# Will this change to a Trainium2 kernel pass its check?

The kernel runs 3 model parts in a row (aimv2, helium, llama1b) on the 8 cores of one Trainium2 chip. It is written with Tile and Bass and kept as a source tree under src/, which a build step joins into one file. The check builds it, runs it in the instruction-level simulator with the race detector on, and compares the outputs with a reference. The source before the change passes.

## The change

~~~diff
--- a/src/aimv2/ffn.py
+++ b/src/aimv2/ffn.py
@@ -1,8 +1,10 @@
+from functools import partial
 from src.aimv2.config import D, EPS, HC, KD, KH, ROOT, rows_of
 from src.aimv2.plan import DOWN, GATE, HIDT, SUMS, UP
 from src.common.dims import ACT, ALU, BF16, F32, P, cols
 from src.common.exchange import SCATTER
 from src.common.matmul import accumulate
+from src.common.pipeline import Job
 from src.common.message import root_of_squares
 from src.common.transpose import copy_out
 def root(kit, t):
@@ -37,12 +39,13 @@
     copy_out(kit, hidT[:, :full, :], bank[:, :full, :], "dve")
     copy_out(kit, hidT[: rows_of(full), full, :], bank[: rows_of(full), full, :], "act")
 def down(kit, t):
-    arena = kit.arena
+    arena, jobs = kit.arena, []
     hidT, w, part = arena("a.hidT", t), arena("a.w_d"), arena("a.part", t)
-    for half in range(2):
-        out = arena.bank(DOWN, [P, D // 2], F32)
+    for half, engine in enumerate(("dve", "act")):
+        bank, out = arena.bank(DOWN, [P, D // 2], F32), part[:, half * 4 : half * 4 + 4, :]
         pairs = [(hidT[: rows_of(f), f, :], w[: rows_of(f), f, cols(half, D // 2)]) for f in range(KH)]
-        accumulate(kit, out[:], pairs)
-        copy_out(kit, part[:, half * 4 : half * 4 + 4, :], out[:].rearrange("p (r c) -> p r c", c=P), "act" if half else "dve")
+        full = bank[:].rearrange("p (r c) -> p r c", c=P)
+        jobs.append(Job(bank, bank[:], pairs).to(engine, partial(copy_out, kit, out, full, engine), part))
+    kit.pipelines.run("down", jobs)
     kit.exchange.send(arena("a.part_all", t)[:], part[:], SCATTER)
 
--- a/src/aimv2/outproj.py
+++ b/src/aimv2/outproj.py
@@ -3,7 +3,7 @@
 from src.common.columns import column
 from src.common.dims import ACT, F32, P
 from src.common.exchange import SPREAD
-from src.common.matmul import accumulate
+from src.common.pipeline import Job
 from src.common.message import send_squares
 from src.common.transpose import copy_out
 def project(kit, t):
@@ -11,11 +11,13 @@
     mix, w, msg = arena("a.mix_all", t), arena("a.w_o"), arena("a.x1_msg", t)
     bank = arena.bank(OUT, [P, P], F32)
     pairs = [(arena("a.xr")[:, t, :], kit.const.eye[:])]
-    accumulate(kit, bank[:], pairs + [(w[:, k, :], mix[:, k, :]) for k in range(KD)])
-    kit.nc.scalar.activation(msg[:], bank[:], ACT.Copy, scale=column(kit, "aimv2_g_m"))
+    job = Job(bank, bank[:], pairs + [(w[:, k, :], mix[:, k, :]) for k in range(KD)])
+    sq, x1, scalar = arena("a.sq", t), arena("a.x1", t), kit.nc.scalar
+    job.to("act", lambda: scalar.activation(msg[:], bank[:], ACT.Copy, scale=column(kit, "aimv2_g_m")), msg)
+    job.to("act", lambda: scalar.activation(sq[:], bank[:], ACT.Square), sq)
+    job.to("dve", lambda: copy_out(kit, x1[:], bank[:], "dve"), x1)
+    kit.pipelines.run("project", [job])
     kit.exchange.send(arena("a.x1_all", t)[:], msg[:], SPREAD)
-    kit.nc.scalar.activation(arena("a.sq", t)[:], bank[:], ACT.Square)
-    copy_out(kit, arena("a.x1", t)[:], bank[:], "dve")
 def sums(kit, t):
     send_squares(kit, kit.arena("a.sq", t), kit.arena("a.sums", t), kit.arena("a.x1_sums", t), SUMS)
 
--- a/src/aimv2/qkv.py
+++ b/src/aimv2/qkv.py
@@ -2,14 +2,16 @@
 from src.aimv2.plan import QK, V
 from src.common.dims import F32, P, cols
 from src.common.matmul import accumulate
+from src.common.pipeline import Job
 from src.common.transpose import copy_out
 QUERY, KEY, VALUE = 0, 1, 2
 HALF = T // 2
 def query_key(kit, which, half):
     arena, part = kit.arena, cols(half, HALF)
     w, hT, bank = arena("a.w_qkv"), arena("a.hT"), arena.bank(QK, [P, HALF], F32)
-    accumulate(kit, bank[:], [(w[:, k, which, :], hT[:, k, part]) for k in range(KD)])
-    copy_out(kit, arena("a.kT" if which else "a.qT")[:, part], bank[:], "act")
+    out = arena("a.kT" if which else "a.qT")
+    job = Job(bank, bank[:], [(w[:, k, which, :], hT[:, k, part]) for k in range(KD)])
+    kit.pipelines.run("qk", [job.to("act", lambda: copy_out(kit, out[:, part], bank[:], "act"), out)])
 def values(kit, half):
     arena, n = kit.arena, TILES // 2
     w, hT, bank = arena("a.w_qkv"), arena("a.hT"), arena.bank(V, [P, n, P], F32)
--- a/src/common/kit.py
+++ b/src/common/kit.py
@@ -9,6 +9,7 @@
     const: object = None
     exchange: object = None
     stream: object = None
+    pipelines: object = None
     core: object = None
     last_matmul: object = None
     notes: dict = field(default_factory=dict)
--- a/src/common/order.py
+++ b/src/common/order.py
@@ -5,5 +5,6 @@
     return tc.manual_schedule(engines=ALL)
 def wait_for(tc, section, earlier):
     why = mybir.DependencyInfo(mybir.DependencyClass.Sync, mybir.DependencyReason.DATA)
-    tc.add_manual_dep(section, earlier.ins.name, why, reason="queue policy")
+    name = earlier.name if hasattr(earlier, "name") else earlier.ins.name
+    tc.add_manual_dep(section, name, why, reason="queue policy")
 
--- /dev/null
+++ b/src/common/pipeline.py
@@ -0,0 +1,38 @@
+from src.common.matmul import accumulate
+SETS = 6
+ENGINES = ("pe", "act", "dve")
+class Job:
+    def __init__(self, bank, view, pairs):
+        self.bank, self.view, self.pairs, self.out = bank, view, list(pairs), []
+    def to(self, engine, issue, written):
+        self.out.append((engine, issue, written))
+        return self
+class Pipelines:
+    def __init__(self, kit):
+        self.kit, self.used = kit, 0
+        self.sets = [[kit.tc.alloc_semaphore(f"pipe_{e}{i}") for e in ENGINES] for i in range(SETS)]
+    def run(self, name, jobs):
+        kit = self.kit
+        sems = dict(zip(ENGINES, self.sets[self.used % SETS]))
+        self.used += 1
+        counts, tiles = dict.fromkeys(ENGINES, 0), {e: [] for e in ENGINES}
+        queues, done = {"act": kit.nc.scalar, "dve": kit.nc.vector}, {}
+        with kit.tc.tile_critical(name=f"{name}{self.used}", done=done) as section:
+            for job in jobs:
+                accumulate(kit, job.view, job.pairs)
+                kit.last_matmul.then_inc(sems["pe"], 1)
+                counts["pe"] += 1
+                tiles["pe"] += [job.bank[:]] + [kit.arena.tile_of(ap)[:] for pair in job.pairs for ap in pair]
+                for engine, issue, written in job.out:
+                    if not counts[engine] or tiles[engine][-1] is not job:
+                        queues[engine].wait_ge(sems["pe"], counts["pe"])
+                    issue().then_inc(sems[engine], 1)
+                    counts[engine] += 1
+                    tiles[engine] += [job.bank[:], written[:], job]
+            for e in ENGINES:
+                if counts[e]:
+                    done[sems[e], counts[e]] = unique(ap for ap in tiles[e] if not isinstance(ap, Job))
+        kit.last_matmul = section
+def unique(aps):
+    return list({ap.tensor.name: ap for ap in aps}.values())
+
--- a/src/common/transpose.py
+++ b/src/common/transpose.py
@@ -4,7 +4,6 @@
         kit.last_matmul = kit.nc.tensor.transpose(bank[: block.free_size(), i, :rows], block, kit.const.eye[:rows, :rows])
 def copy_out(kit, out, in_, engine):
     if engine == "act":
-        kit.nc.scalar.copy(out, in_)
-    else:
-        kit.nc.vector.tensor_copy(out, in_)
+        return kit.nc.scalar.copy(out, in_)
+    return kit.nc.vector.tensor_copy(out, in_)
 
--- a/src/helium/outproj.py
+++ b/src/helium/outproj.py
@@ -1,5 +1,5 @@
 from src.common.dims import CORES, F32, P
-from src.common.matmul import accumulate
+from src.common.pipeline import Job
 from src.common.transpose import copy_out
 from src.helium.config import HEADS, Y, source
 from src.helium.plan import OUT
@@ -10,8 +10,8 @@
     both = kit.const.eye[:].unsqueeze(1).to_broadcast([P, 2, P])
     pairs = [(arena("a.y_msg", source(i))[:], both)]
     pairs += [(mix[:, r, h, :], w[:, r * HEADS + h, :, :]) for r in range(CORES) for h in range(HEADS)]
-    accumulate(kit, bank[:], pairs)
-    copy_out(kit, y[:], bank[:], "act")
+    job = Job(bank, bank[:], pairs).to("act", lambda: copy_out(kit, y[:], bank[:], "act"), y)
+    kit.pipelines.run("project", [job])
 def send(kit, i):
     slots = [kit.arena("h.y_all", i)[:, r] for r in range(CORES)]
     kit.exchange.send_home(slots, kit.arena("h.y", i)[:])
--- a/src/main.py
+++ b/src/main.py
@@ -9,6 +9,7 @@
 from src.common.dims import CORES
 from src.common.exchange import open_exchange
 from src.common.kit import Kit
+from src.common.pipeline import Pipelines
 from src.common.stream import Stream
 from src.helium import config as h_config
 from src.helium import plan as h_plan
@@ -29,6 +30,6 @@
                 nc.vector.memset(t[:], 0.0)
         received = [t for b in RECEIVED for t in arena.all_of(b.name)]
         kit.exchange = stack.enter_context(open_exchange(tc, received, len(received) + CORES))
-        kit.stream = Stream(kit, LOADS)
+        kit.stream, kit.pipelines = Stream(kit, LOADS), Pipelines(kit)
         schedule.run(kit, ORDER)
 
~~~

## Review

The change moves several matmul groups and their copies into manually synchronised sections with six reused semaphore sets. This look asks which files make up src/ before the memory, semaphores and orders are followed.

~~~text
$ wc -l src/*
    1 src/NAME
   26 src/aimv2/attend.py
   19 src/aimv2/config.py
   47 src/aimv2/ffn.py
   16 src/aimv2/fold.py
   26 src/aimv2/loads.py
   20 src/aimv2/norm_in.py
   20 src/aimv2/outproj.py
   11 src/aimv2/output.py
   49 src/aimv2/plan.py
   18 src/aimv2/qkv.py
  206 src/build.py
   19 src/chunks.py
   77 src/common/arena.py
   44 src/common/columns.py
   41 src/common/consts.py
   13 src/common/dims.py
   55 src/common/exchange.py
   14 src/common/kit.py
    4 src/common/matmul.py
   16 src/common/message.py
   10 src/common/norm.py
    8 src/common/order.py
   10 src/common/rope.py
   11 src/common/softmax.py
   25 src/common/stream.py
    9 src/common/transpose.py
    9 src/common/warm.py
   32 src/helium/attend.py
   16 src/helium/config.py
   12 src/helium/fold.py
   16 src/helium/loads.py
   21 src/helium/outproj.py
   35 src/helium/plan.py
   31 src/helium/qkv.py
   12 src/llama1b/cache.py
   18 src/llama1b/config.py
   18 src/llama1b/loads.py
   24 src/llama1b/mix.py
   29 src/llama1b/outproj.py
   42 src/llama1b/plan.py
   54 src/llama1b/qkv.py
   37 src/llama1b/scores.py
   33 src/main.py
   38 src/order.py
    7 src/schedule.py
   92 src/steps.py
 1391 total
~~~

The listing shows a small tree with arena.py, exchange.py, matmul.py and order.py under src/common. This look asks how arena.py places tiles and PSUM banks, and whether it has the tile_of method that the new pipeline.py uses.

~~~text
$ cat -n src/common/arena.py | sed -n '1,77p'
1	from typing import NamedTuple
2	from src.common.dims import BANK, P, PSUM, SIZE
3	LIMIT = 190 * 1024
4	START, END = "start", "end"
5	class Buffer(NamedTuple):
6	    name: str
7	    shape: tuple
8	    dtype: object
9	    born: str
10	    dies: str
11	    count: int = 1
12	    rows: int = P
13	    shared: bool = False
14	    @property
15	    def bytes(self):
16	        n = SIZE[self.dtype]
17	        for d in self.shape:
18	            n *= d
19	        return -(-n // 32) * 32
20	    def life(self, index, order):
21	        def places(steps):
22	            if steps in (START, END):
23	                return [-1 if steps == START else len(order)]
24	            if steps.startswith("load:"):
25	                return loading(*map(int, steps.split(":")[1:]), order)
26	            every = self.count == 1 or self.shared
27	            mine = [i for i, s in enumerate(order) if s[0] in steps.split() and (every or s[1] == index)]
28	            assert mine, f"{self.name}: no step {steps} {index}"
29	            return mine
30	        return min(places(self.born)), max(places(self.dies))
31	def loading(first, end, order):
32	    places, done = [], 0
33	    for i, step in enumerate(order):
34	        if step[0] == "load":
35	            if done < end and done + step[1] > first:
36	                places.append(i)
37	            done += step[1]
38	    return places
39	def lay_out(buffers, order):
40	    placed, offsets = [], {}
41	    todo = [(b, i, *b.life(i, order)) for b in buffers for i in range(b.count)]
42	    todo.sort(key=lambda x: (x[2] - x[3], -x[0].bytes))
43	    for b, i, lo, hi in todo:
44	        assert lo <= hi, (b.name, i)
45	        start = 0
46	        for s, e in sorted((s, e) for s, e, l, h in placed if l <= hi and lo <= h):
47	            if start + b.bytes <= s:
48	                break
49	            start = max(start, e)
50	        placed.append((start, start + b.bytes, lo, hi))
51	        offsets[b.name, i] = start
52	    return offsets, max(e for _, e, _, _ in placed)
53	class Arena:
54	    def __init__(self, tc, stack, buffers, order):
55	        names = [b.name for b in buffers]
56	        assert len(set(names)) == len(names), "two buffers share a name"
57	        self.buffers = {b.name: b for b in buffers}
58	        self.offsets, top = lay_out(buffers, order)
59	        assert top <= LIMIT, f"the plan needs {top} bytes of SBUF"
60	        self.sbuf = stack.enter_context(tc.tile_pool(name="arena", bufs=1))
61	        self.psum = stack.enter_context(tc.tile_pool(name="banks", bufs=1, space=PSUM))
62	        self.tiles, self.turn = {}, {}
63	    def __call__(self, name, index=0):
64	        if (name, index) not in self.tiles:
65	            b = self.buffers[name]
66	            assert index < b.count, (name, index)
67	            label = name.replace(".", "_") + f"_{index}"
68	            self.tiles[name, index] = self.sbuf.tile([b.rows, *b.shape], b.dtype, name=label, offset=self.offsets[name, index])
69	        return self.tiles[name, index]
70	    def all_of(self, name):
71	        return [self(name, i) for i in range(self.buffers[name].count)]
72	    def tile_of(self, view):
73	        return next(t for t in self.tiles.values() if t[:].tensor.name == view.tensor.name)
74	    def bank(self, ring, shape, dtype):
75	        turn = self.turn[ring] = self.turn.get(ring, -1) + 1
76	        index = ring[turn % len(ring)]
77	        return self.psum.tile(list(shape), dtype, name=f"bank{index}", offset=index * BANK)
~~~

arena.py lines 72 to 73 define tile_of, which searches arena tiles by tensor name; banks are fresh PSUM tiles at fixed offsets (lines 74 to 77). This look asks whether kit.const.eye is an arena tile, so that tile_of finds it.

~~~text
$ cat -n src/common/consts.py | sed -n '1,41p'
1	from src.common.arena import END, START, Buffer
2	from src.common.dims import ALU, BF16, F32, P
3	MASKED = -(2.0**100)
4	ZEROED = ("eye", "causal", "pick", "pairs", "turn64", "lower", "upper")
5	BUFFERS = [
6	    Buffer("c.eye", (P,), BF16, START, END),
7	    Buffer("c.ones", (P,), BF16, START, END),
8	    Buffer("c.ones32", (P,), F32, START, END, rows=16),
9	    Buffer("c.minus_half", (16,), F32, START, END),
10	    Buffer("c.causal", (P,), BF16, START, END),
11	    Buffer("c.pick", (16,), BF16, START, END),
12	    Buffer("c.pairs", (8, 16), BF16, START, END),
13	    Buffer("c.turn64", (P,), BF16, START, END),
14	    Buffer("c.lower", (P,), BF16, START, END),
15	    Buffer("c.upper", (P,), BF16, START, END),
16	]
17	class Consts:
18	    def __init__(self, kit):
19	        nc, arena = kit.nc, kit.arena
20	        self.nc = nc
21	        for b in BUFFERS:
22	            setattr(self, b.name[2:], arena(b.name))
23	        nc.vector.memset(self.minus_half[:], -0.5)
24	        for t in (self.ones, self.ones32):
25	            nc.vector.memset(t[:], 1.0)
26	        nc.vector.memset(arena("c.nothing")[:], 0.0)
27	        for name in ZEROED:
28	            nc.vector.memset(getattr(self, name)[:], 0.0)
29	        self.mark(self.eye[:], [[-1, P]], 0)
30	    def rest(self):
31	        self.mark(self.causal[:], [[-1, P]], 0, compare=ALU.is_ge, fill=MASKED)
32	        self.mark(self.pick[:], [[-2, 16]], -1)
33	        self.mark(self.pairs[:64], [[-2, 8], [1, 16]], 0, step=0)
34	        self.mark(self.pairs[64:], [[-2, 8], [1, 16]], -1, step=0)
35	        halves = self.turn64[:].rearrange("p (b two i) -> p b two i", two=2, i=32)
36	        self.mark(halves[:, :, 0], [[-64, 2], [-1, 32]], -32, fill=-1.0)
37	        self.mark(halves[:, :, 1], [[-64, 2], [-1, 32]], 0)
38	        for t, base in ((self.lower, 0), (self.upper, -64)):
39	            self.mark(t[:].rearrange("p (b i) -> p b i", i=64), [[0, 2], [-1, 64]], base)
40	    def mark(self, out, pattern, base, step=1, compare=ALU.not_equal, fill=1.0):
41	        self.nc.gpsimd.affine_select(out=out, in_=out, compare_op=compare, fill=fill, base=base, pattern=pattern, channel_multiplier=step)
~~~

The change relies on tile_critical with several semaphores in done, reused over sections. This look asks which pages in docs/ speak of sections with done and of reusing a semaphore in several sections.

~~~text
$ grep -rnE 'done=|tile_critical' docs
(library or docs, not printed)
~~~

The grep pointed to 02-tile.md lines 118 to 160. This look asks what the page says of entry waits, done counts, semaphore sharing and left-out accesses.

~~~text
$ cat -n docs/trainium-docs/programming-models/02-tile.md | sed -n '114,170p'
(library or docs, not printed)
~~~

The grep pointed to 02-tile.md lines 312 to 330 for exceptions of Sync dependencies and section bodies. This look asks which hardware and PE conditions the kernel must keep itself inside a section body.

~~~text
$ cat -n docs/trainium-docs/programming-models/02-tile.md | sed -n '300,340p'
(library or docs, not printed)
~~~

The arena places banks from a ring per purpose. The down diff takes two DOWN banks ahead of one section. This look asks which banks DOWN holds in the aimv2 plan.

~~~text
$ cat -n src/aimv2/plan.py | sed -n '1,49p'
1	from src.aimv2.config import HC, KD, KH, T, TILES
2	from src.common.arena import END, START, Buffer
3	from src.common.dims import BF16, CORES, F32, P
4	RECEIVED = [
5	    Buffer("a.mix_all", (KD, P), BF16, START, "a.project", TILES),
6	    Buffer("a.x1_all", (KD, P), BF16, START, "a.gate a.up", TILES),
7	    Buffer("a.x1_sums", (2 * P,), BF16, START, "a.root_x1", TILES, rows=CORES),
8	    Buffer("a.part_all", (CORES, P), BF16, START, "a.fold", TILES),
9	    Buffer("a.y_all", (KD, P), BF16, START, END, TILES),
10	    Buffer("a.y_sums", (2 * P,), BF16, START, END, TILES, rows=CORES),
11	]
12	BUFFERS = RECEIVED + [
13	    Buffer("a.x", (KD * P,), BF16, START, "a.scale", TILES),
14	    Buffer("a.xr", (TILES, P), BF16, START, "a.project"),
15	    Buffer("a.stats", (2,), F32, "a.squares", "a.scale", TILES),
16	    Buffer("a.xn", (KD * P,), BF16, "a.squares", "a.turn", TILES),
17	    Buffer("a.hT", (KD, T), BF16, "a.turn", "a.query_key a.values"),
18	    Buffer("a.w_qkv", (KD, 3, P), BF16, START, "a.query_key a.values"),
19	    Buffer("a.w_o", (KD, P), BF16, START, "a.project"),
20	    Buffer("a.w_g", (KD, HC), BF16, START, "a.gate"),
21	    Buffer("a.w_u", (KD, HC), BF16, START, "a.up"),
22	    Buffer("a.w_d", (KH, KD * P), BF16, START, "a.down"),
23	    Buffer("a.qT", (T,), BF16, "a.query_key", "a.scores"),
24	    Buffer("a.kT", (T,), BF16, "a.query_key", "a.scores"),
25	    Buffer("a.v", (TILES, P), BF16, "a.values", "a.mix"),
26	    Buffer("a.soft", (4,), F32, "a.scores", "a.norm", TILES),
27	    Buffer("a.p", (T,), BF16, "a.scores", "a.turn_p", TILES),
28	    Buffer("a.pT", (TILES, P), BF16, "a.turn_p", "a.mix", TILES),
29	    Buffer("a.mix", (P,), BF16, "a.mix", END, TILES),
30	    Buffer("a.x1", (P,), F32, "a.project", "a.fold", TILES),
31	    Buffer("a.x1_msg", (P,), BF16, "a.project", END, TILES),
32	    Buffer("a.sq", (P,), BF16, "a.project", "a.sums_x1", TILES),
33	    Buffer("a.sums", (2 * P,), BF16, "a.sums_x1", END, TILES, rows=1),
34	    Buffer("a.sq_y", (P,), BF16, "a.fold", "a.sums_y a.fold", TILES, shared=True),
35	    Buffer("a.sums2", (2 * P,), BF16, "a.sums_y", END, TILES, rows=1, shared=True),
36	    Buffer("a.rms", (3,), F32, "a.root_x1", "a.finish", TILES),
37	    Buffer("a.tanh", (HC,), F32, "a.activate", "a.activate", TILES),
38	    Buffer("a.gate", (HC,), F32, "a.activate", "a.finish", TILES),
39	    Buffer("a.hid", (HC,), BF16, "a.finish", "a.turn_hid", TILES),
40	    Buffer("a.hidT", (KH, P), BF16, "a.turn_hid", "a.down", TILES),
41	    Buffer("a.part", (CORES, P), BF16, "a.down", END, TILES),
42	    Buffer("a.y_msg", (P,), BF16, "a.fold", END, TILES),
43	    Buffer("a.y_rows", (KD * P,), BF16, "a.rows", END, TILES),
44	]
45	IN, QK, V = (0, 1), (3, 4), (5, 2)
46	SCORE, PT, MIX = (6, 7), (0, 1), (5, 2)
47	OUT, SUMS = (0, 1), (7,)
48	GATE, UP, HIDT, DOWN = (3, 4), (5, 6), (7,), (0, 1)
49	FOLD, ROWS = (2,), (0, 1)
~~~

The docs gave a bank collision rule for a PE write beside a DVE read, and the section of project now reads one bank from ACT and DVE with no order. This look asks what the docs and their memory pages say of two engines reading one PSUM bank.

~~~text
$ grep -rnE 'same.bank|collision|same PSUM bank' docs
(library or docs, not printed)
~~~

The docs grep pointed to 02-psum.md lines 183 to 189. This look asks whether ACT and DVE reads of one bank in one section, as in project, count as a collision, and whether the simulator reports it.

~~~text
$ cat -n docs/trainium-docs/memories/02-psum.md | sed -n '181,212p'
(library or docs, not printed)
~~~

02-psum.md lines 187 to 206 say that an unordered ACT read and DVE read of one bank and quadrant conflict, and that the detector reports them. This look asks where the library stubs define the bank collision.

~~~text
$ grep -rnE 'class BassInstruction|class TileCriticalGuard|def then_inc|PSUM_COLLISION|bank.collision|bank_collision' lib/concourse
(library or docs, not printed)
~~~

The last grep pointed to race_detector.pyi line 48. This look asks which access pairs the detector counts there.

~~~text
$ cat -n lib/concourse/race_detector.pyi | sed -n '30,80p'
(library or docs, not printed)
~~~

race_detector.pyi counts unordered ACT and DVE reads of one PSUM bank quadrant as a conflict, a kind of race. In project, ACT and DVE both read bank.

## Verdict

1. The change puts matmuls and copies of query_key, the project functions of aimv2 and helium, and down into tile_critical bodies with done=. In such a body Tile adds no waits between instructions (02-tile.md line 118).
2. Heaviest risk: in aimv2 project, scalar.activation reads bank for msg and sq, and the copy into x1 on DVE reads the same bank. In pipeline.py each engine waits for sems["pe"] at 1; neither waits for the other. Before, outside a section, Tile serialised the accesses that different engines made to one bank within one tensor (02-tile.md line 303). 02-psum.md lines 187 to 206 and race_detector.pyi lines 44 to 49 count unordered reads by two engines in one bank and quadrant as PsumBankConflict, a RaceCondition. The tile is [P, P], so both engines touch the same quadrants. This likely fires.
3. In down, DOWN is (0, 1): DVE reads one bank and ACT the other, each after its own pe count. This is closed for collisions.
4. Set reuse: values count from entry, and an increment waits for the previous section's count (line 157). Set reuse is closed.
5. tile_of: eye is the arena tile c.eye, and the other operands in aimv2's outproj.py come from arena. tile_of is closed there.
6. Result: the race detector likely stops the run at the first project.

Forecast: data race.

## The check

~~~text
tile_stack_aimv2_helium_llama1b.py: 46 modules, 1278 lines
E   concourse.bass_interp.WorkerRaceCondition: Worker process crashed during simulation: 1 (exit code 1), 2 (exit code 1), 3 (exit code 1), 4 (exit code 1), 5 (exit code 1), 6 (exit code 1), 7 (exit code 1), 8 (exit code 1)
E   Worker 1 raised bass_rust.PsumBankConflict: PSUM bank conflict (core 0): DVE READ(bank1_614) and the earlier Activation READ(bank1_614) both use PSUM bank 1, partitions 0-31, and nothing orders them: the earlier instruction is Activation instruction #25 and engine DVE is only synchronized with Activation instructions through #23. Two engines may not access one 2048-byte PSUM bank within the same 32-partition quadrant at the same time, reads included and whether or not their bytes overlap (here partitions 0-127 on Activation and 0-127 on DVE): the bank is one single-ported RAM per partition and the hardware does not arbitrate. On trn2 the NEFF runs to completion and NRT reports TRAINIUM_NC_ERROR_TYPE_PSUM_COLLISION (NRT_EXEC_COMPLETED_WITH_ERR, code 1004), a colliding read can return corrupted data and a colliding Activation or DVE write is mostly dropped; measured for every pairing of a PE write, an Activation read or write and a DVE read or write in one block, clean across quadrants and across banks. Order the two with a semaphore wait, or put them on different banks. (neuron-cc
E   Prior Instruction I-629 : ACT Activation wait:S[DMAHW1_88]>=16 out=[dt.bfloat16@a_x1_msg_1_613_set:[[128, 128], [1, 128]]] in=[dt.float32@bank1_614_set:[[128, 128], [1, 128]], 0, dt.float32@g_columns1_0_607_set:[[3, 128], [1, 1]], 0] func=ActivationFunctionType.Copy  update:S[pipe_act4]++1 layer=timed_kernel
E   Current Instruction I-632 : DVE TensorCopy wait:S[pipe_pe4]>=1 out=[dt.float32@a_x1_1_616_set:[[128, 128], [1, 128]]] in=[dt.float32@bank1_614_set:[[128, 128], [1, 128]]]  update:S[pipe_dve4]++1 layer=timed_kernel
E   Prior READ AP: PhysicalAccessPattern(ap=[[128, 128], [1, 128]], offset=0, dtype=dt.float32, dynamic_ap_info=None, memref='bank1_614', memsetref='bank1_614_set', shape_register=None, bass_ap=None)
E   Current READ AP: PhysicalAccessPattern(ap=[[128, 128], [1, 128]], offset=0, dtype=dt.float32, dynamic_ap_info=None, memref='bank1_614', memsetref='bank1_614_set', shape_register=None, bass_ap=None)
E   Prior Instruction Traceback:
E     File "test_sim_stack_aimv2_helium_llama1b.py", line 1161, in test_tile_stack_aimv2_helium_llama1b
E       _rtest()
E     File "test_sim_stack_aimv2_helium_llama1b.py", line 867, in test_tile_stack_aimv2_helium_llama1b
E       _ret = tile_stack_aimv2_helium_llama1b_kernel(tc, ins, outs)
E     File "src/main.py:34, in tile_stack_aimv2_helium_llama1b_kernel
E       schedule__run(kit, order__ORDER)
E     File "src/schedule.py:6, in schedule__run
E       steps__STEPS[name](kit, *args)
E     File "src/aimv2/outproj.py:19, in aimv2_outproj__project
E       kit.pipelines.run("project", [job])
E     File "src/common/pipeline.py:29, in run
E       issue().then_inc(sems[engine], 1)
E     File "src/aimv2/outproj.py:16, in <lambda>
E       job.to("act", lambda: scalar.activation(msg[:], bank[:], common_dims__ACT.Copy, scale=common_columns__column(kit, "aimv2_g_m")), msg)
E   Current Instruction Traceback:
E     File "test_sim_stack_aimv2_helium_llama1b.py", line 1161, in test_tile_stack_aimv2_helium_llama1b
E       _rtest()
E     File "test_sim_stack_aimv2_helium_llama1b.py", line 867, in test_tile_stack_aimv2_helium_llama1b
E       _ret = tile_stack_aimv2_helium_llama1b_kernel(tc, ins, outs)
E     File "src/main.py:34, in tile_stack_aimv2_helium_llama1b_kernel
E       schedule__run(kit, order__ORDER)
E     File "src/schedule.py:6, in schedule__run
E       steps__STEPS[name](kit, *args)
E     File "src/aimv2/outproj.py:19, in aimv2_outproj__project
E       kit.pipelines.run("project", [job])
E     File "src/common/pipeline.py:29, in run
E       issue().then_inc(sems[engine], 1)
E     File "src/aimv2/outproj.py:18, in <lambda>
E       job.to("dve", lambda: common_transpose__copy_out(kit, x1[:], bank[:], "dve"), x1)
E     File "src/common/transpose.py:8, in common_transpose__copy_out
E       return kit.nc.vector.tensor_copy(out, in_)
E   (The other workers' errors are in this exception's `raised`, and on stderr.)
1 failed
~~~

## Finding the cause

The check reported PsumBankConflict on bank1_614: DVE read I-632 waits only for pipe_pe4, while ACT read I-629 is unordered with it. This look asks whether check.log shows anything else raised, and whether the build warned of drains.

~~~text
$ grep -rnE 'PsumBankConflict|RaceCondition|[Ww]arning|drains|Deadlock' check.log
1:WARNING: tile_critical section (traced at src/common/pipeline.py:20) still waits and drains, because done= leaves out g_columns1_0_607
2:WARNING: tile_critical section (traced at src/common/pipeline.py:20) still waits and drains, because done= leaves out g_columns1_0_607
3:WARNING: tile_critical section (traced at src/common/pipeline.py:20) still waits and drains, because done= leaves out g_columns1_0_607
4:WARNING: tile_critical section (traced at src/common/pipeline.py:20) still waits and drains, because done= leaves out g_columns1_0_607
497:E   concourse.bass_interp.WorkerRaceCondition: Worker process crashed during simulation: 1 (exit code 1), 2 (exit code 1), 3 (exit code 1), 4 (exit code 1), 5 (exit code 1), 6 (exit code 1), 7 (exit code 1), 8 (exit code 1)
498:E   Worker 1 raised bass_rust.PsumBankConflict: PSUM bank conflict (core 0): DVE READ(bank1_614) and the earlier Activation READ(bank1_614) both use PSUM bank 1, partitions 0-31, and nothing orders them: the earlier instruction is Activation instruction #25 and engine DVE is only synchronized with Activation instru
542:WARNING  concourse:_compat.py:1116 tile_critical section (traced at src/common/pipeline.py:20) still waits and drains, because done= leaves out g_columns1_0_607
543:WARNING  concourse:_compat.py:1116 tile_critical section (traced at src/common/pipeline.py:20) still waits and drains, because done= leaves out g_columns1_0_607
544:WARNING  concourse:_compat.py:1116 tile_critical section (traced at src/common/pipeline.py:20) still waits and drains, because done= leaves out g_columns1_0_607
545:WARNING  concourse:_compat.py:1116 tile_critical section (traced at src/common/pipeline.py:20) still waits and drains, because done= leaves out g_columns1_0_607
~~~

The traceback places both reads under pipeline.py line 29, in one loop over job.out. This look asks how the lines of that loop now stand, so that a wait between engines of one job can be placed.

~~~text
$ cat -n src/common/pipeline.py | sed -n '10,37p'
10	class Pipelines:
11	    def __init__(self, kit):
12	        self.kit, self.used = kit, 0
13	        self.sets = [[kit.tc.alloc_semaphore(f"pipe_{e}{i}") for e in ENGINES] for i in range(SETS)]
14	    def run(self, name, jobs):
15	        kit = self.kit
16	        sems = dict(zip(ENGINES, self.sets[self.used % SETS]))
17	        self.used += 1
18	        counts, tiles = dict.fromkeys(ENGINES, 0), {e: [] for e in ENGINES}
19	        queues, done = {"act": kit.nc.scalar, "dve": kit.nc.vector}, {}
20	        with kit.tc.tile_critical(name=f"{name}{self.used}", done=done) as section:
21	            for job in jobs:
22	                accumulate(kit, job.view, job.pairs)
23	                kit.last_matmul.then_inc(sems["pe"], 1)
24	                counts["pe"] += 1
25	                tiles["pe"] += [job.bank[:]] + [kit.arena.tile_of(ap)[:] for pair in job.pairs for ap in pair]
26	                for engine, issue, written in job.out:
27	                    if not counts[engine] or tiles[engine][-1] is not job:
28	                        queues[engine].wait_ge(sems["pe"], counts["pe"])
29	                    issue().then_inc(sems[engine], 1)
30	                    counts[engine] += 1
31	                    tiles[engine] += [job.bank[:], written[:], job]
32	            for e in ENGINES:
33	                if counts[e]:
34	                    done[sems[e], counts[e]] = unique(ap for ap in tiles[e] if not isinstance(ap, Job))
35	        kit.last_matmul = section
36	def unique(aps):
37	    return list({ap.tensor.name: ap for ap in aps}.values())
~~~

check.log shows the bank conflict raised by worker 1 (core 0) and four warnings that a section keeps its drains over g_columns1; the only other error class matched is the WorkerRaceCondition that wraps it. pipeline.py lines 26 to 28 give each engine only a wait for pe. Does a wait between the engines of one job clear the conflict?

The message names bank1_614: the ACT activation I-629, traced to outproj.py line 16, and the DVE TensorCopy I-632, traced to line 18, both read PSUM bank 1 on partitions 0-127. I-632 waits for pipe_pe4 >= 1 and DVE knows ACT only through instruction 23, while I-629 is 25. In pipeline.py lines 26 to 28 each engine of a job waits only for sems["pe"], so after the last matmul ACT and DVE may read the bank at once. Tile adds no wait between the instructions of a tile_critical body, whereas the copies before the change stood outside one. Moving both readers into one section without a wait between them set it off. The patch makes an engine wait for the engine that used the job's bank just before it.

~~~diff
--- a/src/common/pipeline.py
+++ b/src/common/pipeline.py
@@ -23,9 +23,11 @@
                 kit.last_matmul.then_inc(sems["pe"], 1)
                 counts["pe"] += 1
                 tiles["pe"] += [job.bank[:]] + [kit.arena.tile_of(ap)[:] for pair in job.pairs for ap in pair]
+                last = "pe"
                 for engine, issue, written in job.out:
-                    if not counts[engine] or tiles[engine][-1] is not job:
-                        queues[engine].wait_ge(sems["pe"], counts["pe"])
+                    if engine != last:
+                        queues[engine].wait_ge(sems[last], counts[last])
+                        last = engine
                     issue().then_inc(sems[engine], 1)
                     counts[engine] += 1
                     tiles[engine] += [job.bank[:], written[:], job]
~~~

The check likely passes. In project DVE waits for the act count 2, reached after both ACT reads of the bank, and ACT waits for pe at 1. In down each engine still waits for its own pe count. The four warnings about g_columns1 and the drains likely remain, at a cost of time alone.

~~~text
tile_stack_aimv2_helium_llama1b.py: 46 modules, 1280 lines
Relative error of output 0 in the simulator: 3.845e-03
Relative error of output 1 in the simulator: 5.928e-03
Relative error of output 2 in the simulator: 7.244e-03
1 passed
~~~

The fix was run again with one part left out at a time (lines of the changed kernel):
- src/common/pipeline.py:26: needed; without it: E   UnboundLocalError: cannot access local variable 'last' where it is not associated with a value
- src/common/pipeline.py:27: needed; without it: E   concourse.bass_interp.WorkerRaceCondition: Worker process crashed during simulation: 1 (exit code 1), 2 (exit code 1), 3 (exit code 1), 4 (exit code 1), 5 (exit code 1), 6 (exit code 1), 7 (exit c

## Why

In src/aimv2/outproj.py the changed project gives one job two ACT reads and one DVE read of the same bank, inside one tile_critical section. The loop in src/common/pipeline.py placed waits on sems["pe"] alone, so nothing there ordered ACT and DVE with each other. The run raised PsumBankConflict on bank1_614: the DVE TensorCopy I-632 waited for pipe_pe4 >= 1, and nothing ordered it with the ACT read I-629. With DVE waiting for ACT's count instead, which follows ACT's own wait for the matmuls, the check passed; with line 27 of the fix left out, the run ended in WorkerRaceCondition again.

To carry away: in these runs, ACT and DVE reads of one PSUM bank in the same quadrants failed when both were ordered only after the matmuls, and held where the reads were also ordered with each other.

Read before the verdict: src/common/arena.py:1-77, src/common/consts.py:1-41, docs/trainium-docs/programming-models/02-tile.md:114-170, docs/trainium-docs/programming-models/02-tile.md:300-340, src/aimv2/plan.py:1-49, docs/trainium-docs/memories/02-psum.md:181-212, lib/concourse/race_detector.pyi:30-80.
